# Will this change to a Trainium2 kernel pass its check?

The kernel runs 3 model parts in a row (opt350, modernb, gemma1b) on the 8 cores of one Trainium2 chip. It is written with Tile and Bass and kept as a source tree under src/, which a build step joins into one file. The check builds it, runs it in the instruction-level simulator with the race detector on, and compares the outputs with a reference. The source before the change passes.

## The change

~~~diff
--- a/src/common/stream.py
+++ b/src/common/stream.py
@@ -3,41 +3,62 @@
 from src.common.lanes import At, columns
 RUN = 1152
 RING = 12
+AHEAD = 4
 RATE = 0.26e6
 ISSUE = 0.4
 START = 2.0
 def split(cols, most=RUN):
     return next(r for r in range(min(most, cols), 0, -1) if cols % r == 0)
-def matrix(out, src, rows=P):
+def matrix(out, src, rows=P, chunks=None):
     cols = src.shape[1]
     r = split(cols)
     view = src.rearrange("(k p) c -> p k c", p=rows)
-    return [(out[:, :, at : at + r], view[:, :, at : at + r]) for at in range(0, cols, r)]
+    n = view.shape[1]
+    step = chunks or n
+    return [(out[:, k : k + step, at : at + r], view[:, k : k + step, at : at + r]) for at in range(0, cols, r) for k in range(0, n, step)]
 class Stream:
     def __init__(self, ctx, behind):
         self.ctx, self.n, self.done, self.arrival, self.queue, self.behind = ctx, 0, START, {}, {}, behind
         self.ring = [ctx.tc.alloc_semaphore(f"stream{i}") for i in range(RING)]
-    def load(self, name, transfers, engine=None, after=None):
-        ctx, sem = self.ctx, self.ring[self.n % RING]
-        self.n += 1
-        engine = engine or ctx.nc.sync
-        size = sum(columns(out) for out, _ in transfers) * transfers[0][0].shape[0] * 2
-        self.done = self.arrival[name] = max(self.done, ctx.nc.busy["tensor"] + 2.0) + max(size / RATE, ISSUE * len(transfers))
+    def sems(self, n):
+        self.n += n
+        return [self.ring[i % RING] for i in range(self.n - n, self.n)]
+    def expect(self, name, transfers):
+        size = sum(columns(out) * out.shape[0] for out, _ in transfers) * 2
+        self.done = self.arrival[name] = max(self.done, self.ctx.nc.busy["tensor"] + 2.0) + max(size / RATE, ISSUE * len(transfers))
+    def load(self, name, transfers, engine=None):
+        ctx, (sem,) = self.ctx, self.sems(1)
+        self.expect(name, transfers)
         with ctx.tc.tile_critical(name=f"load_{name}", done={(sem, 16 * len(transfers)): [ctx.arena(name)[:]]}):
-            if after is not None:
-                section = ctx.tc.active_crit_inst
-                info = mybir.DependencyInfo(mybir.DependencyClass.Sync, mybir.DependencyReason.DATA)
-                ctx.tc.add_manual_dep(section, after.ins.name, info, reason="pace of the weight stream")
             for out, in_ in transfers:
-                engine.dma_start(out=out, in_=in_).then_inc(sem, 16)
+                (engine or ctx.nc.sync).dma_start(out=out, in_=in_).then_inc(sem, 16)
+    def paced(self, loads, after):
+        ctx, sems, units, done = self.ctx, self.sems(AHEAD), [], {}
+        for name, transfers in loads.items():
+            self.expect(name, transfers)
+            for out, in_ in transfers:
+                units.append((sems[len(units) % AHEAD], 16 * (len(units) // AHEAD), out, in_))
+            for sem, before, *_ in units[-min(AHEAD, len(transfers)) :]:
+                done[(sem, before + 16)] = [ctx.arena(name)[:]]
+        with ctx.tc.tile_critical(name="load_" + "_".join(loads), done=done):
+            info = mybir.DependencyInfo(mybir.DependencyClass.Sync, mybir.DependencyReason.DATA)
+            ctx.tc.add_manual_dep(ctx.tc.active_crit_inst, after.ins.name, info, reason="pace of the weight stream")
+            for sem, before, out, in_ in units:
+                if before:
+                    ctx.nc.sync.wait_ge(sem, before)
+                ctx.nc.sync.dma_start(out=out, in_=in_).then_inc(sem, 16)
     def later(self, name, make):
         self.queue[name] = make
     def sent(self, exchange):
-        arena = self.ctx.arena
-        for name in self.behind.get(exchange, "").split():
-            here, arena.now = arena.now, arena.phase_of[arena.bufs[name].born]
-            self.load(name, self.queue.pop(name)(), after=self.ctx.nc.last_of[arena.lane])
-            arena.now = here
+        arena, names = self.ctx.arena, self.behind.get(exchange, "").split()
+        if not names:
+            return
+        here, loads = arena.now, {}
+        for name in names:
+            arena.now = arena.phase_of[arena.bufs[name].born]
+            loads[name] = self.queue.pop(name)()
+        self.paced(loads, self.ctx.nc.last_of[arena.lane])
+        arena.now = here
     def need(self, *names):
         assert not any(name in self.queue for name in names), f"{names} are needed before schedule.LOADS starts them"
         return At(max(self.arrival[name] for name in names))
--- a/src/gemma1b/load.py
+++ b/src/gemma1b/load.py
@@ -5,8 +5,11 @@
 from src.common.vectors import Columns
 from src.gemma1b.config import CH, FC, HEADS, KVC, QC, SEQ, SPLIT, WIDE
 GAINS = ("g_a", "g_a2", "g_m", "g_m2")
+RUN = 6
 def keys(ctx, name):
-    return [(ctx.arena(f"g_{name}")[:, b], ctx.ins[f"gemma1b_{name}_past"][b, 0].rearrange("(p c) e -> p c e", c=CH)) for b in range(SEQ)]
+    view = lambda b: ctx.ins[f"gemma1b_{name}_past"][b, 0].rearrange("(p c) e -> p c e", c=CH)
+    runs = [slice(c, min(c + RUN, CH)) for c in range(0, CH, RUN)]
+    return [(ctx.arena(f"g_{name}")[:, b, c], view(b)[:, c]) for b in range(SEQ) for c in runs]
 def qkv(ctx):
     w, at, parts = ctx.arena("g_wqkv"), 0, []
     for name, width in (("q", QC), ("k", KVC), ("v", KVC)):
@@ -14,7 +17,7 @@
         at += width
     return parts
 def queue(ctx):
-    whole = lambda name, source, rows=P: (name, lambda: matrix(ctx.arena(name)[:], ctx.ins[f"gemma1b_{source}"][:, :], rows))
+    whole = lambda name, source, rows=P: (name, lambda: matrix(ctx.arena(name)[:], ctx.ins[f"gemma1b_{source}"][:, :], rows, 1))
     for name, make in [
         ("g_wqkv", lambda: qkv(ctx)), ("g_k", lambda: keys(ctx, "k")),
         ("g_v", lambda: keys(ctx, "v")), whole("g_wgate", "w_gate"), whole("g_wo", "w_o"), whole("g_wdown", "w_down", FC), whole("g_wup", "w_up"),
--- a/src/modernb/load.py
+++ b/src/modernb/load.py
@@ -2,5 +2,5 @@
 WEIGHTS = {"m_wq": "w_q", "m_wk": "w_k", "m_wv": "w_v", "m_wo": "w_o", "m_wgate": "w_gate", "m_wup": "w_up", "m_wdown": "w_down"}
 def queue(ctx):
     for name, source in WEIGHTS.items():
-        ctx.stream.later(name, lambda name=name, source=source: matrix(ctx.arena(name)[:], ctx.ins[f"modernb_{source}"][:, :]))
+        ctx.stream.later(name, lambda name=name, source=source: matrix(ctx.arena(name)[:], ctx.ins[f"modernb_{source}"][:, :], chunks=1))
 
~~~

## Review

The diff moves the paced weight loads behind each exchange into one critical section with waits on four shared semaphores. Where does src/common/stream.py use its semaphores, the ring and the done map before the change?

~~~text
$ cat -n src/common/stream.py | sed -n '1,60p'
1	from concourse import mybir
2	from src.common.base import P
3	from src.common.lanes import At, columns
4	RUN = 1152
5	RING = 12
6	RATE = 0.26e6
7	ISSUE = 0.4
8	START = 2.0
9	def split(cols, most=RUN):
10	    return next(r for r in range(min(most, cols), 0, -1) if cols % r == 0)
11	def matrix(out, src, rows=P):
12	    cols = src.shape[1]
13	    r = split(cols)
14	    view = src.rearrange("(k p) c -> p k c", p=rows)
15	    return [(out[:, :, at : at + r], view[:, :, at : at + r]) for at in range(0, cols, r)]
16	class Stream:
17	    def __init__(self, ctx, behind):
18	        self.ctx, self.n, self.done, self.arrival, self.queue, self.behind = ctx, 0, START, {}, {}, behind
19	        self.ring = [ctx.tc.alloc_semaphore(f"stream{i}") for i in range(RING)]
20	    def load(self, name, transfers, engine=None, after=None):
21	        ctx, sem = self.ctx, self.ring[self.n % RING]
22	        self.n += 1
23	        engine = engine or ctx.nc.sync
24	        size = sum(columns(out) for out, _ in transfers) * transfers[0][0].shape[0] * 2
25	        self.done = self.arrival[name] = max(self.done, ctx.nc.busy["tensor"] + 2.0) + max(size / RATE, ISSUE * len(transfers))
26	        with ctx.tc.tile_critical(name=f"load_{name}", done={(sem, 16 * len(transfers)): [ctx.arena(name)[:]]}):
27	            if after is not None:
28	                section = ctx.tc.active_crit_inst
29	                info = mybir.DependencyInfo(mybir.DependencyClass.Sync, mybir.DependencyReason.DATA)
30	                ctx.tc.add_manual_dep(section, after.ins.name, info, reason="pace of the weight stream")
31	            for out, in_ in transfers:
32	                engine.dma_start(out=out, in_=in_).then_inc(sem, 16)
33	    def later(self, name, make):
34	        self.queue[name] = make
35	    def sent(self, exchange):
36	        arena = self.ctx.arena
37	        for name in self.behind.get(exchange, "").split():
38	            here, arena.now = arena.now, arena.phase_of[arena.bufs[name].born]
39	            self.load(name, self.queue.pop(name)(), after=self.ctx.nc.last_of[arena.lane])
40	            arena.now = here
41	    def need(self, *names):
42	        assert not any(name in self.queue for name in names), f"{names} are needed before schedule.LOADS starts them"
43	        return At(max(self.arrival[name] for name in names))
~~~

Which lines of src/ call the stream's load, later, sent and need, set LOADS, or build transfers through matrix?

~~~text
$ grep -rnE 'stream|LOADS|matrix\(|behind|\.sent\(|tile_critical|alloc_semaphore|last_of' src
src/opt350/proj.py:12:    yield ctx.stream.need("o_wo")
src/opt350/ffn.py:10:    yield ctx.stream.need("o_wup")
src/opt350/ffn.py:22:    yield ctx.stream.need("o_wdown")
src/opt350/load.py:4:from src.common.stream import matrix
src/opt350/load.py:15:        ctx.stream.load(f"o_x{i}", [(out[:, c], src[:, c]) for c in (slice(0, 512), slice(512, 1024))], (nc.sync, nc.scalar)[i])
src/opt350/load.py:18:        ctx.stream.load(f"o_w{name}", [(A(f"o_w{name}")[:], src)], (nc.scalar, nc.sync, nc.sync)[n])
src/opt350/load.py:21:    ctx.stream.load("o_b_v", [(A("o_b_v")[:], ins["opt350_b_v"][:].rearrange("(o c) -> o c", o=1))])
src/opt350/load.py:24:        ctx.stream.load(f"o_x{i}", [(ctx.arena(f"o_x{i}")[:], ctx.ins["opt350_x"][i * P : (i + 1) * P, :])])
src/opt350/load.py:27:    ctx.stream.load("o_rows", [(ctx.arena("o_rows")[n : n + 1], row(name)) for n, name in enumerate(ROWS)])
src/opt350/load.py:34:    ctx.stream.load(f"o_xown{b.i}", parts)
src/opt350/load.py:36:    ctx.stream.load("o_wo", matrix(ctx.arena("o_wo")[:], ctx.ins["opt350_w_o"][:, :]))
src/opt350/load.py:38:    A, ins, load = ctx.arena, ctx.ins, ctx.stream.load
src/opt350/load.py:39:    load("o_wup", matrix(A("o_wup")[:].rearrange("p k m c -> p k (m c)"), ins["opt350_w_up"][:, :]))
src/opt350/load.py:40:    load("o_wdown", matrix(A("o_wdown")[:], ins["opt350_w_down"][:, :]))
src/opt350/qkv.py:9:        yield ctx.stream.need(f"o_x{i}")
src/gemma1b/attention.py:57:    yield ctx.stream.need("g_v")
src/gemma1b/ffn.py:15:    yield ctx.stream.need("g_wo")
src/gemma1b/ffn.py:39:    yield ctx.stream.need("g_wgate", "g_wup")
src/gemma1b/ffn.py:67:    yield ctx.stream.need("g_wdown")
src/gemma1b/load.py:4:from src.common.stream import matrix
src/gemma1b/load.py:13:        parts += matrix(w[:, :, at : at + width], ctx.ins[f"gemma1b_w_{name}"][:, :])
src/gemma1b/load.py:17:    whole = lambda name, source, rows=P: (name, lambda: matrix(ctx.arena(name)[:], ctx.ins[f"gemma1b_{source}"][:, :], rows))
src/gemma1b/load.py:22:        ctx.stream.later(name, make)
src/gemma1b/load.py:26:    ctx.stream.load("g_gain_rows", [(A("g_gain_rows")[i : i + 1], row(name)) for i, name in enumerate(GAINS)])
src/gemma1b/load.py:31:    yield ctx.stream.need("g_gain_rows", "g_vectors")
src/gemma1b/load.py:52:    yield ctx.stream.need("g_k")
src/gemma1b/qkv.py:22:    yield ctx.stream.need("g_wqkv")
src/modernb/tables.py:14:        ctx.stream.load(f"m_raw{s.name}", parts)
src/modernb/ffn.py:16:    yield ctx.stream.need("m_wo")
src/modernb/ffn.py:36:    yield ctx.stream.need("m_wgate", "m_wup")
src/modernb/ffn.py:49:    yield ctx.stream.need("m_wdown")
src/modernb/load.py:1:from src.common.stream import matrix
src/modernb/load.py:5:        ctx.stream.later(name, lambda name=name, source=source: matrix(ctx.arena(name)[:], ctx.ins[f"modernb_{source}"][:, :]))
src/modernb/qkv.py:43:    yield ctx.stream.need("m_wq", "m_wk", "m_wv")
src/schedule.py:9:from src.common.stream import Stream
src/schedule.py:35:    ("g_load_w", "g_qkv g_rope", "room", "g_keys behind_g_keys"),
src/schedule.py:51:LOADS = {
src/schedule.py:85:        "behind_g_keys": lambda: [behind(ctx, "g_keys")],
src/schedule.py:129:def behind(ctx, stage):
src/schedule.py:130:    ctx.stream.sent(stage)
(59 lines in all)
~~~

Old load takes one ring semaphore per section and sets the done count at 16 times the transfers; schedule.py line 51 holds LOADS. Open hazards: one section waits for every slot of a group, counts on reused semaphores, a blocked sync queue, memory placement. Which names share a group and which phases surround them?

~~~text
$ cat -n src/schedule.py | sed -n '1,80p'
1	from contextlib import ExitStack
2	from types import SimpleNamespace
3	from src.common.arena import Arena
4	from src.common.consts import Consts
5	from src.common.exchange import Exchange
6	from src.common.gelu import COMMON_SET, load_table
7	from src.common.lanes import FLIGHTS, FREE, Lanes, Meter, ordered
8	from src.common.pipeline import Pipeline, Steps
9	from src.common.stream import Stream
10	from src.gemma1b import attention as g_attention
11	from src.gemma1b import ffn as g_ffn
12	from src.gemma1b import finish as g_finish
13	from src.gemma1b import load as g_load
14	from src.gemma1b import plan as g_plan
15	from src.gemma1b import qkv as g_qkv
16	from src.modernb import attention as m_attention
17	from src.modernb import ffn as m_ffn
18	from src.modernb import finish as m_finish
19	from src.modernb import keys as m_keys
20	from src.modernb import load as m_load
21	from src.modernb import plan as m_plan
22	from src.modernb import qkv as m_qkv
23	from src.modernb import tables as m_tables
24	from src.modernb.config import FAST, SET0, SET1
25	from src.opt350 import attention, ffn, finish, load, proj, qkv
26	from src.opt350 import plan as opt_plan
27	from src.opt350.config import BLOCKS
28	B0, B1 = BLOCKS
29	PHASES = [
30	    ("o_load", "", "", ""),
31	    ("", "", "o_qkv0 o_attn0", ""),
32	    ("m_load_a", "o_proj0 o_gather0 o_ffn0", "o_xT1 gains0 windows o_qkv1 ropes o_attn1", ""),
33	    ("m_load_f", "o_sum0 m_norm0 m_qkv0 m_keys0", "o_attn1b o_mix1 gains1 o_proj1 o_gather1", "gainsm0 g_tables gainsm1"),
34	    ("g_load_k", "m_attnf m_projf m_ffnf g_in", "o_ffn1 switch o_sum1", ""),
35	    ("g_load_w", "g_qkv g_rope", "room", "g_keys behind_g_keys"),
36	    ("g_load_o", "g_scores g_mix", "m_norm1 m_qkv1", ""),
37	    ("g_load_d", "g_swap g_proj", "m_keys1 m_q1 o_y0", ""),
38	    ("", "g_up g_down g_out", "m_attn0 m_attn1 m_proj1 m_hid1 m_ffn", "m_proj0 m_hid0"),
39	    ("", "", "m_out", ""),
40	]
41	PHASE_OF = {name: i for i, row in enumerate(PHASES) for names in row for name in names.split()}
42	NEEDS = {
43	    "o_gather0": "gains0", "m_norm0": "windows ropes", "g_scores": "g_keys", "switch": "m_keys0",
44	    "g_qkv": "g_tables switch", "g_keys": "m_keys0", "m_keys1": "switch",
45	    "g_swap": "switch", "g_up": "m_qkv1", "m_attn0": "m_keys0", "m_proj0": "m_attn0",
46	    "o_sum1": "gainsm1", "m_hid0": "m_attn1", "m_hid1": "m_hid0", "m_ffn": "h_of_g_up",
47	}
48	FASTER = {"g_up": "m_attn1", "o_sum0": "o_proj1 gainsm0"}
49	REQUIRES = {name: f"{NEEDS.get(name, '')} {FASTER.get(name, '')}" for name in {**NEEDS, **FASTER}}
50	TURNS = {"o_ffn0": ("o_attn1b", "o_mix1"), "m_proj0": ("m_attn1",)}
51	LOADS = {
52	    "o_x100": "m_wq m_wk m_wv", "o_mix1": "m_wo", "o_part0": "m_wgate", "o_x111": "m_wup", "m_keys0": "m_wdown g_wqkv",
53	    "o_part1": "g_k g_v", "m_keys1": "g_wo", "g_keys": "g_wgate", "g_mix": "g_wup g_wdown",
54	}
55	def stages(ctx):
56	    attend1, attend1b, attend1c = attention.in_parts(ctx, B1)
57	    m_attend0, m_attend1 = m_attention.in_parts(ctx)
58	    return {
59	        "o_qkv0": lambda: [ctx.consts.products(), qkv.transpose_x(ctx, B0), ctx.consts.more_products(), qkv.qkv(ctx, B0, ctx.columns.turn)],
60	        "o_attn0": lambda: [attention.attend(ctx, B0.tiles), proj.exchange_mix(ctx, B0)],
61	        "gains0": lambda: [load.early_gains(ctx, B0)],
62	        "gains1": lambda: [load.early_gains(ctx, B1)],
63	        "o_xT1": lambda: [qkv.transpose_x(ctx, B1)],
64	        "windows": lambda: [m_tables.windows(ctx)],
65	        "ropes": lambda: [m_tables.ropes(ctx)],
66	        "g_tables": lambda: [g_load.constants(ctx)],
67	        "o_qkv1": lambda: [qkv.qkv(ctx, B1)],
68	        "o_proj0": lambda: [proj.project(ctx, B0)],
69	        "o_gather0": lambda: [proj.gather_x1(ctx, B0)],
70	        "o_ffn0": lambda: [ffn.up(ctx, B0), ffn.down(ctx, B0)],
71	        "o_attn1": lambda: [attend1()],
72	        "o_attn1b": lambda: [attend1b()],
73	        "o_sum0": lambda: [finish.finish(ctx, B0)],
74	        "o_mix1": lambda: [attend1c(), proj.exchange_mix(ctx, B1)],
75	        "m_norm0": lambda: [m_keys.send_fast_rows(ctx), m_qkv.norm(ctx, SET0)],
76	        "m_qkv0": lambda: [m_qkv.qkv(ctx, SET0)],
77	        "m_keys0": lambda: [m_keys.exchange(ctx, SET0)],
78	        "o_proj1": lambda: [proj.project(ctx, B1)],
79	        "o_gather1": lambda: [proj.gather_x1(ctx, B1)],
80	        "m_attnf": lambda: [m_attention.attend_fast(ctx)],
~~~

The grep listed 59 lines and showed 40, so its list is not complete. Which lines of lib/concourse define tile_critical, its done map, active_crit_inst and add_manual_dep, where the counts on the semaphores are interpreted?

~~~text
$ grep -rnE 'def tile_critical|active_crit_inst|def add_manual_dep|done=|def alloc_semaphore|crit_done' lib/concourse
(library or docs, not printed)
~~~

The diff reads arena.now, phase_of, bufs and born, and sent now sets arena.now for each name in turn and opens the common section with the last name's phase. Which lines of src/common define the arena, its lanes, the tile placement and last_of?

~~~text
$ grep -rnE 'class |phase_of|\.now\b|born|last_of|tile_critical|alloc_semaphore|add_manual_dep' src/common
src/common/clock.py:16:class Clock:
src/common/arena.py:9:class Buf:
src/common/arena.py:13:    born: str
src/common/arena.py:34:def place(bufs, phase_of, limit=SBUF_BYTES, tries=800):
src/common/arena.py:36:    life = {b.name: (phase_of[b.born], phase_of[b.dies]) for b in bufs}
src/common/arena.py:43:        span = min(life[q.name][0] for q in below), max(phase_of[b.dies] for b in above)
src/common/arena.py:50:    used = [sum(b.bytes for b in bufs if life[b.name][0] <= i <= life[b.name][1]) for i in range(max(phase_of.values()) + 1)]
src/common/arena.py:68:class Arena:
src/common/arena.py:69:    def __init__(self, tc, bufs, phase_of):
src/common/arena.py:72:        self.offsets, self.top = place(bufs, phase_of)
src/common/arena.py:73:        self.phase_of, self.now, self.lane = phase_of, 0, "main"
src/common/arena.py:78:        self.before = {b.name: [q.name for q in bufs if self.shares(b, q) and phase_of[q.dies] <= phase_of[b.born] and q.dies != b.born] for b in bufs}
src/common/arena.py:85:        return all(self.can_make(b.name) for b in self.bufs.values() if b.born == stage and b.name not in self.tiles)
src/common/arena.py:87:        return {b.name: [q for q in self.before[b.name] if self.bufs[q].dies not in self.traced] for b in self.bufs.values() if b.born == stage and not self.can_make(b.name)}
src/common/arena.py:95:        lo, hi = self.phase_of[b.born], self.phase_of[b.dies]
src/common/arena.py:96:        assert lo <= self.now <= hi, f"{name} lives in phases {lo}..{hi} ({b.born}..{b.dies}), used in {self.now}"
src/common/stream.py:16:class Stream:
src/common/stream.py:19:        self.ring = [ctx.tc.alloc_semaphore(f"stream{i}") for i in range(RING)]
src/common/stream.py:26:        with ctx.tc.tile_critical(name=f"load_{name}", done={(sem, 16 * len(transfers)): [ctx.arena(name)[:]]}):
src/common/stream.py:30:                ctx.tc.add_manual_dep(section, after.ins.name, info, reason="pace of the weight stream")
src/common/stream.py:38:            here, arena.now = arena.now, arena.phase_of[arena.bufs[name].born]
src/common/stream.py:39:            self.load(name, self.queue.pop(name)(), after=self.ctx.nc.last_of[arena.lane])
src/common/stream.py:40:            arena.now = here
src/common/lanes.py:7:class At:
src/common/lanes.py:31:class Engine:
src/common/lanes.py:53:                meter.last_of[meter.arena.lane] = made
src/common/lanes.py:56:class Meter:
src/common/lanes.py:61:        self.ready, self.last, self.last_of, self.section = 0.0, None, {}, None
src/common/lanes.py:81:class Lanes:
src/common/lanes.py:95:        arena.now, arena.lane = arena.phase_of[name], lane
src/common/consts.py:5:class Consts:
src/common/vectors.py:2:class Columns:
src/common/tiled.py:4:class Rows:
src/common/exchange.py:5:class Exchange:
src/common/pipeline.py:5:class Pipeline:
src/common/pipeline.py:8:        self.full, self.empty = ([ctx.tc.alloc_semaphore(f"{name}_{what}{i}") for i in range(RING)] for what in ("full", "empty"))
src/common/pipeline.py:21:            with self.ctx.tc.tile_critical(name=f"{self.name}{self.n}", done=done):
src/common/pipeline.py:30:class Steps:
~~~

LOADS groups m_wdown with g_wqkv, g_k with g_v and g_wup with g_wdown; arena.py line 96 asserts the phase of a used buffer. The changed section takes each done tile in the last name's phase. How does the arena create tiles and track shared memory?

~~~text
$ cat -n src/common/arena.py | sed -n '66,125p'
66	        offsets |= {b.name: offsets[below[0].name] + b.at for b in every if b.over == over}
67	    return offsets, top
68	class Arena:
69	    def __init__(self, tc, bufs, phase_of):
70	        self.tc = tc
71	        self.bufs = {b.name: b for b in bufs}
72	        self.offsets, self.top = place(bufs, phase_of)
73	        self.phase_of, self.now, self.lane = phase_of, 0, "main"
74	        self.tiles, self.consts, self.turns, self.traced = {}, {}, {}, set()
75	        self.bank_order, self.unread, self.held, self.bank_count = list(range(MAIN_BANKS)), set(), set(), {}
76	        self.fast_turn = 4
77	        self.fast_rests, self.quiet = True, [0.0] * 8
78	        self.before = {b.name: [q.name for q in bufs if self.shares(b, q) and phase_of[q.dies] <= phase_of[b.born] and q.dies != b.born] for b in bufs}
79	    def shares(self, b, q):
80	        at, to = self.offsets[b.name], self.offsets[q.name]
81	        return b is not q and at < to + q.bytes and to < at + b.bytes
82	    def can_make(self, name):
83	        return all(self.bufs[q].dies in self.traced for q in self.before[name])
84	    def can_start(self, stage):
85	        return all(self.can_make(b.name) for b in self.bufs.values() if b.born == stage and b.name not in self.tiles)
86	    def blockers(self, stage):
87	        return {b.name: [q for q in self.before[b.name] if self.bufs[q].dies not in self.traced] for b in self.bufs.values() if b.born == stage and not self.can_make(b.name)}
88	    def open(self, stack):
89	        tc = self.tc
90	        self.pool = stack.enter_context(tc.tile_pool(name="plan", bufs=1))
91	        self.small = stack.enter_context(tc.tile_pool(name="work", bufs=2))
92	        self.banks = stack.enter_context(tc.tile_pool(name="banks", bufs=1, space=bass.MemoryType.PSUM))
93	    def __call__(self, name):
94	        b = self.bufs[name]
95	        lo, hi = self.phase_of[b.born], self.phase_of[b.dies]
96	        assert lo <= self.now <= hi, f"{name} lives in phases {lo}..{hi} ({b.born}..{b.dies}), used in {self.now}"
97	        if name not in self.tiles:
98	            busy = [q for q in self.before[name] if self.bufs[q].dies not in self.traced]
99	            assert not busy, f"{name} lies on bytes of {busy}, which are still in use"
100	            self.tiles[name] = self.pool.tile(list(b.shape), b.dtype, name=name, offset=self.offsets[name])
101	        return self.tiles[name]
102	    def slot(self, name):
103	        n = self.turns[name] = self.turns.get(name, -1) + 1
104	        t = self(name)
105	        return t[:, n % t.shape[1]]
106	    def work(self, name, shape, dtype, bufs=2):
107	        name = f"{name}_{self.lane}"
108	        return self.small.tile(list(shape), dtype, name=name, tag=name, bufs=bufs)
109	    def const(self, value):
110	        if value not in self.consts:
111	            t = self.consts[value] = self.small.tile([128, 1], F32, name=f"const{len(self.consts)}", bufs=1)
112	            self.tc.nc.gpsimd.memset(t[:], value)
113	        return self.consts[value]
114	    def bank(self, shape, dtype=F32, tag="any"):
115	        tag = {
116	            ("fast", "any"): "fast", ("fast", "mix"): "fast", ("fast", "x2"): "turn",
117	            ("main", "any"): "main", ("main", "x2"): "mix", ("side", "any"): "main", ("side", "x2"): "main",
118	        }.get((self.lane, tag), tag)
119	        if tag not in ("main", "borrowed"):
120	            at = {"fast": self.fast_turn, "turn": 6, "mix": 7}[tag]
121	            if tag == "fast":
122	                at = 9 - at if at in self.held else at
123	                assert at not in self.held, "both banks of the fast lane are held"
124	                self.fast_turn, self.bank_count[at] = 9 - at, 1
125	            return self.bank_at(at, shape, dtype)
~~~

The library search named lib/concourse/tile_rust.pyi, line 849, as the definition of tile_critical. What does its text require of a done map?

~~~text
$ cat -n lib/concourse/tile_rust.pyi | sed -n '845,924p'
(library or docs, not printed)
~~~

The diff changes the regions written for the m_ weights and for the g_ weights other than g_wqkv, and the phase assertion depends on the birth stage of each name. Which lines of src/ give birth, death and shape to the grouped buffers?

~~~text
$ grep -rnE 'Buf\(|"(g_w[a-z]+|g_k|g_v|m_w[a-z]+)"|^(CH|SEQ|FC|QC|KVC|WIDE|SPLIT|SBUF_BYTES)\b' src
src/opt350/plan.py:10:    Buf("core", (128, 1), F32, "o_load", "windows"),
src/opt350/plan.py:11:    Buf("causal", (128, 128), BF16, "o_load", "o_attn1b"),
src/opt350/plan.py:12:    *(Buf(f"rep{m}", (m, 128), BF16, "o_qkv0", "o_qkv0") for m in (16, 32, 64)),
src/opt350/plan.py:13:    Buf("vector_rows", (34, 128), BF16, "o_load", "o_qkv0"),
src/opt350/plan.py:14:    Buf("o_b_v", (1, 128), BF16, "o_load", "o_qkv1"),
src/opt350/plan.py:15:    *(Buf(f"o_x{i}", (128, D), BF16, "o_load", "o_qkv0" if i < 2 else "o_qkv1") for i in range(TT)),
src/opt350/plan.py:16:    *(Buf(f"o_w{n}", (128, KC, 128), BF16, "o_load", "o_qkv1") for n in "qkv"),
src/opt350/plan.py:17:    Buf("o_xT", (128, KC, T), BF16, "o_qkv0", "o_qkv1"),
src/opt350/plan.py:18:    Buf("o_qT", (128, 2, T), BF16, "o_qkv0", "o_attn1b"),
src/opt350/plan.py:19:    Buf("o_kT", (128, T), BF16, "o_qkv0", "o_attn1b"),
src/opt350/plan.py:20:    Buf("o_v", (128, TT, 128), BF16, "o_qkv0", "o_attn1b"),
src/opt350/plan.py:21:    Buf("o_p0", (128, 3, 256), BF16, "o_attn0", "o_attn0"),
src/opt350/plan.py:22:    Buf("o_pt0", (128, 2, 2, 128), BF16, "o_attn0", "o_attn0"),
src/opt350/plan.py:23:    Buf("o_p1", (128, 3, 768), BF16, "o_attn1", "o_attn1b"),
src/opt350/plan.py:24:    Buf("o_pt1", (128, 2, TT, 128), BF16, "o_attn1", "o_attn1b"),
src/opt350/plan.py:25:    Buf("o_mixT", (128, T), BF16, "o_attn0", "o_mix1"),
src/opt350/plan.py:26:    Buf("o_wo", (128, KC, D), BF16, "o_load", "o_proj1"),
src/opt350/plan.py:27:    Buf("o_wup", (128, KC, FM, 128), BF16, "o_load", "o_ffn1"),
src/opt350/plan.py:28:    Buf("o_wdown", (128, FM, D), BF16, "o_load", "o_ffn1"),
src/opt350/plan.py:29:    Buf("o_rows", (6, D), BF16, "o_load", "o_sum1"),
src/opt350/plan.py:34:        Buf(f"o_xown{i}", (128, w), BF16, "o_load", f"o_proj{i}"),
src/opt350/plan.py:35:        Buf(f"o_mixR{i}", (128, 8, b.own), BF16, "o_qkv0", f"o_proj{i}"),
src/opt350/plan.py:36:        Buf(f"o_hat{i}", (128, w), BF16, f"o_proj{i}", f"o_gather{i}"),
src/opt350/plan.py:37:        Buf(f"o_x1Tg{i}", (128, KC, b.own), BF16, f"o_proj{i}", f"o_proj{i}"),
src/opt350/plan.py:38:        Buf(f"o_x1T{i}", (128, KC, b.own), BF16, f"o_proj{i}", f"o_gather{i}"),
src/opt350/plan.py:39:        *(Buf(name, (128, 8, piece.stop - piece.start, b.own), BF16, "o_qkv0", f"o_ffn{i}") for name, piece in b.pieces.items()),
src/opt350/plan.py:40:        Buf(f"o_x1g{i}", (128, w), BF16, f"o_gather{i}", f"o_gather{i}"),
src/opt350/plan.py:41:        Buf(f"o_x1{i}", (128, w), BF16, f"o_gather{i}", f"o_sum{i}"),
src/opt350/plan.py:42:        Buf(f"o_hT{i}", (128, FM, b.n), BF16, f"o_ffn{i}", f"o_ffn{i}"),
src/opt350/plan.py:43:        *(Buf(f"o_part{i}{g}", (128, D), BF16, f"o_ffn{i}", f"o_ffn{i}", over=" ".join(b.pieces), at=2 * D * g) for g in range(b.groups)),
src/opt350/plan.py:44:        Buf(f"o_partR{i}", (128, b.groups, D), BF16, "o_qkv0", f"o_sum{i}"),
src/opt350/plan.py:45:        Buf(f"o_y{i}", (128, w), BF16, f"o_ffn{i}", "m_proj1"),
src/opt350/plan.py:46:        Buf(f"o_g_a{i}", (128, w), BF16, f"gains{i}", f"o_gather{i}"),
src/opt350/plan.py:47:        Buf(f"o_b_a{i}", (128, w), BF16, f"gains{i}", f"o_gather{i}"),
src/opt350/plan.py:48:        Buf(f"o_g_m{i}", (128, w), BF16, f"gainsm{i}", f"o_sum{i}"),
src/opt350/plan.py:49:        Buf(f"o_b_m{i}", (128, w), BF16, f"gainsm{i}", f"o_sum{i}"),
src/gemma1b/config.py:4:CH = S // 128
src/gemma1b/config.py:7:SEQ = 2
src/gemma1b/config.py:8:SPLIT = [(0, 384), (384, 256), (640, 256), (896, 256)]
src/gemma1b/config.py:9:WIDE = 384
(139 lines in all)
~~~

The .pyi gives only the signature of tile_critical, and arena.py asserts phase at line 96. Still open: whether a reader waits for each done entry of a tile and how a reused semaphore is reset. Which lines of docs/ speak of done= and semaphores of sections?

~~~text
$ grep -rnE 'done=|done map|tile_critical.*(sem|clear|reset)|sem.*(clear|reset|zero|reuse|fresh).*section|section.*(clear|reset|zero|semaphore)' docs
(library or docs, not printed)
~~~

The search pointed to docs/trainium-docs/programming-models/02-tile.md, lines 118 to 180: counts are taken from the section's entry, and a tile under several keys needs all. What must the highest listed value of a semaphore be?

~~~text
$ cat -n docs/trainium-docs/programming-models/02-tile.md | sed -n '136,182p'
(library or docs, not printed)
~~~

02-tile.md, in its text on sections with done=, says that a tile under several keys needs all and that counts start at section entry (line 147), that an increment waits for the previous section's count (line 157; increments from other cores do not, line 174), and that the body has to add exactly the largest listed value (line 168). Still open: whether Engine passes wait_ge inside a section and whether last_of changes. What does lanes.py show?

~~~text
$ cat -n src/common/lanes.py | sed -n '1,80p'
1	from dataclasses import dataclass
2	from concourse import mybir
3	from src.common.clock import FILL, Clock, size
4	FREE = "free"
5	SENT = "sent"
6	@dataclass(frozen=True)
7	class At:
8	    time: float
9	FLIGHT = 7
10	FLIGHT_MAIN = 9
11	FLIGHTS = {"o_mix0": 5.0, "o_gather0": 7.0, "o_mix1": 7.0, "o_ffn0": 7.0, "o_gather1": 8.0, "m_keys0": 9.0, "o_ffn1": 10.0, "g_qkv": 7.0, "g_swap": 6.0, "m_q1": 7.0}
12	SOON = -0.5
13	SIDE = 0.6
14	WARM_MOST = 12
15	WARM_LEAST = 0.25
16	WARM_SLACK = 0.1
17	LEAD = 1.5
18	HOP = 0.06
19	columns = size
20	def cost(engine, name, out, kw):
21	    n = columns(out)
22	    source = kw.get("in_", kw.get("in0"))
23	    narrow = source is not None and source.dtype == mybir.dt.bfloat16
24	    if engine == "vector":
25	        if name in ("tensor_reduce", "bn_stats"):
26	            n = columns(source)
27	        return 0.1 + n * (0.57 if name == "tensor_copy" and narrow else 1.06) / 1000
28	    if engine == "scalar":
29	        return (0.12 if narrow else 0.22) + n * 0.86 / 1000 + (0.09 if "accum_out" in kw else 0.0)
30	    return 0.1 + n * 2.4 / 1000
31	class Engine:
32	    SKIP = ("dma_start", "preload_act_table_set", "partition_id", "wait_ge")
33	    def __init__(self, meter, name, engine):
34	        self.meter, self.name, self.engine = meter, name, engine
35	    def __getattr__(self, name):
36	        call = getattr(self.engine, name)
37	        if name in self.SKIP or not callable(call):
38	            return call
39	        def counted(*args, **kw):
40	            out, meter = kw["out"] if "out" in kw else args[0], self.meter
41	            if self.name == "tensor":
42	                meter.fill()
43	                us, units = meter.clock.product(meter.start("tensor"), out, kw, kw.get("lhsT", args[1] if len(args) > 1 else None))
44	                meter.spend("tensor", us)
45	                meter.clock.add(meter.busy["tensor"], units)
46	            else:
47	                meter.spend(self.name, cost(self.name, name, out, kw))
48	            made = call(*args, **kw)
49	            for key in ("in_", "in0", "in1"):
50	                if key in kw:
51	                    meter.arena.was_read(kw[key].tensor.name, meter.busy[self.name])
52	            if self.name != "gpsimd" and meter.section is None:
53	                meter.last_of[meter.arena.lane] = made
54	            return made
55	        return counted
56	class Meter:
57	    def __init__(self, nc, arena):
58	        self.real, self.arena = nc, arena
59	        self.busy = dict.fromkeys(("tensor", "vector", "scalar", "gpsimd"), 0.0)
60	        self.engines = {name: Engine(self, name, getattr(nc, name)) for name in self.busy}
61	        self.ready, self.last, self.last_of, self.section = 0.0, None, {}, None
62	        self.table, self.clock = None, Clock()
63	    def __getattr__(self, name):
64	        return self.engines[name] if name in self.engines else getattr(self.real, name)
65	    def start(self, engine):
66	        if self.last not in (None, engine):
67	            self.ready = max(self.ready, self.busy[self.last] + HOP)
68	        return max(self.busy[engine], self.ready)
69	    def spend(self, engine, us):
70	        self.busy[engine] = self.start(engine) + us
71	        self.last = engine
72	    def fill(self):
73	        at = self.start("tensor")
74	        gap = at - self.busy["tensor"]
75	        if self.section is None and gap >= WARM_LEAST:
76	            n, one = self.clock.filling(at, gap - WARM_SLACK)
77	            if n > 0:
78	                self.warm(min(n, WARM_MOST), one)
79	    def lighter(self):
80	        return "vector" if self.busy["vector"] <= self.busy["scalar"] + 0.1 else "scalar"
~~~

Arena placement sets tiles at fixed offsets, and lines 94 to 99 need the last name's phase inside each first name's life; the births were not printed. Which plan lines give births, deaths and shapes of the grouped g_ and m_ buffers?

~~~text
$ grep -rnE 'Buf\(f?"(g_w|g_k|g_v|m_w|m_\{|g_\{)|Buf\((n|name|w)\b|^(S|CH|FC|D|KC|QC|KVC|FM|HD|E)\b|^[A-Z, ]+ = ' src
src/opt350/config.py:2:T, D, F = 768, 1024, 4096
src/opt350/config.py:3:HD, HEADS = 64, 2
src/opt350/config.py:4:EPS = 1e-5
src/opt350/config.py:5:TT = T // 128
src/opt350/config.py:6:KC = D // 128
src/opt350/config.py:7:FM = F // 8 // 128
src/opt350/config.py:24:BLOCKS = (Block(0, 0, 256), Block(1, 256, 512))
src/opt350/plan.py:4:SHARDS = {
src/opt350/plan.py:9:BUFS = [
src/opt350/plan.py:39:        *(Buf(name, (128, 8, piece.stop - piece.start, b.own), BF16, "o_qkv0", f"o_ffn{i}") for name, piece in b.pieces.items()),
src/opt350/load.py:8:ROWS = ("b_o", "b_down", "g_a", "b_a", "g_m", "b_m")
src/opt350/load.py:9:COLUMNS = ("b_q", "b_k", "b_up", "g_a", "b_a")
src/gemma1b/config.py:1:TOK, D, F = 16, 1152, 6912
src/gemma1b/config.py:2:HD, HEADS = 256, 4
src/gemma1b/config.py:3:S = 2176
src/gemma1b/config.py:4:CH = S // 128
src/gemma1b/config.py:5:EPS = 1e-6
src/gemma1b/config.py:6:KC = D // 128
src/gemma1b/config.py:7:SEQ = 2
src/gemma1b/config.py:8:SPLIT = [(0, 384), (384, 256), (640, 256), (896, 256)]
src/gemma1b/config.py:9:WIDE = 384
src/gemma1b/config.py:10:QC = 4 * HD // 8
src/gemma1b/config.py:11:KVC = HD // 8
src/gemma1b/config.py:12:QKV = QC + 2 * KVC
src/gemma1b/config.py:13:FH = F // 8
src/gemma1b/config.py:14:FT = FH // 4
src/gemma1b/config.py:15:FC = FT // 2
src/gemma1b/plan.py:4:SHARDS = {
src/gemma1b/plan.py:9:BUFS = [
src/gemma1b/plan.py:10:    Buf("g_k", (128, SEQ, CH, HD), BF16, "g_load_k", "g_keys"),
src/gemma1b/plan.py:11:    Buf("g_kT", (128, SEQ, 2, S), BF16, "g_keys", "g_scores"),
src/gemma1b/plan.py:12:    Buf("g_v", (128, SEQ, CH, HD), BF16, "g_load_k", "g_mix"),
src/gemma1b/plan.py:13:    Buf("g_wqkv", (128, KC, QKV), BF16, "m_load_f", "g_qkv"),
src/gemma1b/plan.py:14:    Buf("g_wgate", (128, KC, FH), BF16, "g_load_o", "g_up", over="g_k"),
src/gemma1b/plan.py:15:    Buf("g_wo", (128, 8, D), BF16, "g_load_o", "g_proj", over="m_wk m_wv"),
src/gemma1b/plan.py:16:    Buf("g_wup", (128, KC, FH), BF16, "g_load_d", "g_up", over="g_kT"),
src/gemma1b/plan.py:17:    Buf("g_wdown", (FC, 8, D), BF16, "g_load_d", "g_down"),
src/gemma1b/plan.py:18:    Buf("g_vectors", (6, 128), BF16, "o_load", "g_tables"),
src/gemma1b/plan.py:28:    Buf("g_vwide", (TOK, SEQ, 8, HD // 8), BF16, "g_in", "g_mix"),
src/gemma1b/plan.py:29:    Buf("g_vn", (1, SEQ, HD), BF16, "g_in", "g_mix"),
(110 lines in all)
~~~

Engine is built in lanes.py line 60 for tensor, vector, scalar and gpsimd, so nc.sync goes straight to the real queue, and last_of changes in line 53 outside it. The gemma1b births hold for g_k, g_v, g_wup and g_wdown; the births of the m_ buffers were not printed. Does the check confirm that counts and order hold?

## Verdict

1. The change splits transfers and puts each LOADS group in one section on nc.sync with four semaphores. Before, each name had a section, one semaphore and a full count.
2. Counts, the weightiest risk: unit i uses semaphore i mod 4 and waits for 16*(i//4), so one transfer is pending on each. g_wup has 9 units (KC = 1152/128), and units 5 to 8 are listed; earlier ones are covered by the waits in the body. g_wdown has 8, units 9 to 16; unit 16 lists 16*4+16 = 80, the whole sum of its semaphore. 02-tile.md, line 147, finishes a tile when all its keys are reached. Closed.
3. Ring reuse: for semaphores listed in done=, Tile shifts the body's wait_ge by what earlier sections have counted, and an increment is held back while the section before still has counts to come (line 157). Increments from other cores are excepted (line 174); these DMAs are the core's own. Closed.
4. Memory: g_k and g_v share birth g_load_k, and g_wup and g_wdown share g_load_d (plan.py, lines 10 to 17). g_wqkv is born m_load_f (line 13), but the births of m_wdown, which shares its group, and of the m_wq group were not printed: open, likely harmless. Tile still orders writes behind earlier work on the tensors (line 153).
5. Coverage: CH = 2176/128 = 17 gives runs 6, 6, 5; matrix steps by 1 where chunks=1 is passed, and g_wqkv, whose calls pass no chunks, keeps whole transfers. Closed.
6. Queue: the waits are for transfers issued before on the same queue. Sends of other cores behind nc.sync and lane choices from arrival times were not read: open, likely only timing.

Forecast: passes.

## The check

~~~text
tile_stack_opt350_modernb_gemma1b.py: 40 modules, 2130 lines
Relative error of output 0 in the simulator: 4.240e-03
Relative error of output 1 in the simulator: 6.497e-03
Relative error of output 2 in the simulator: 9.333e-03
1 passed
~~~

## What the pass rests on

The check passed, with relative errors of 4.240e-03, 6.497e-03 and 9.333e-03, so the counts held in this run. Does the safety rest on the wait in the body?

The wait_ge before a reused semaphore in paced keeps one transfer pending on each of four semaphores. The listed values, such as before + 16 for the last four units of g_wup, name a particular transfer because of it. Without it, g_wdown's increments on the same semaphores can likely help to meet the values listed for g_wup, and a later unit's increments can stand for an earlier unit's. A reader could then start before its weights are written. The race detector should report a semaphore race on a stream semaphore, or a data race on a weight tile.

~~~diff
--- a/src/common/stream.py
+++ b/src/common/stream.py
@@ -44,8 +44,6 @@
             info = mybir.DependencyInfo(mybir.DependencyClass.Sync, mybir.DependencyReason.DATA)
             ctx.tc.add_manual_dep(ctx.tc.active_crit_inst, after.ins.name, info, reason="pace of the weight stream")
             for sem, before, out, in_ in units:
-                if before:
-                    ctx.nc.sync.wait_ge(sem, before)
                 ctx.nc.sync.dma_start(out=out, in_=in_).then_inc(sem, 16)
     def later(self, name, make):
         self.queue[name] = make
~~~

The kernel should build, and the simulator should then stop with SemaphoreRace on one of the stream semaphores, likely at a reader's wait for the first tile of a group such as m_wq.

~~~text
tile_stack_opt350_modernb_gemma1b.py: 40 modules, 2128 lines
E   concourse.bass_interp.WorkerRaceCondition: Worker process crashed during simulation: 1 (exit code 1), 2 (exit code 1), 3 (exit code 1), 4 (exit code 1), 5 (exit code 1), 6 (exit code 1), 7 (exit code 1), 8 (exit code 1)
E   Worker 1 raised bass_rust.SemaphoreRace: PE (I-8209) waits for semaphore $102 stream1 >= 64, which can be met by SP (I-787) (incremented it to 64) and also by SP (I-787) (incremented it to 64), SP (I-791) (incremented it to 80), SP (I-795) (incremented it to 96), SP (I-799) (incremented it to 112), SP (I-1140) (incremented it to 128): on hardware the wait may pass after either.
E   (The other workers' errors are in this exception's `raised`, and on stderr.)
1 failed
~~~

## Why

In `src/common/stream.py`, `paced` spreads a group's transfers on `nc.sync` over four semaphores. Its `wait_ge(sem, before)` holds the next transfer on a semaphore until the section's earlier ones on it are complete, so a listed `before + 16` stands for one particular transfer. The changed kernel passed. With that wait alone removed, worker 1 raised SemaphoreRace: PE's wait for `stream1 >= 64` could be met by SP's I-787 alone, or together with later SP increments, up to 128. The message names no weight tile, and the runs do not isolate the ring's reuse between sections.

Here the weight loads' listed counts held where each was its section's full count on the semaphore or where waits in the body let a section's transfers on it go one at a time; the run without those waits failed.

Read before the verdict: src/common/stream.py:1-60, src/schedule.py:1-80, src/common/arena.py:66-125, lib/concourse/tile_rust.pyi:845-924, docs/trainium-docs/programming-models/02-tile.md:136-182, src/common/lanes.py:1-80.
